# Will this change to a Trainium2 kernel pass its check?

The kernel runs 3 model parts in a row (falcon3, mt5d, qwen306) on the 8 cores of one Trainium2 chip. It is written with Tile and Bass and kept as a source tree under src/, which a build step joins into one file. The check builds it, runs it in the instruction-level simulator with the race detector on, and compares the outputs with a reference. The source before the change passes.

## The change

~~~diff
--- a/src/falcon3/front.py
+++ b/src/falcon3/front.py
@@ -92,9 +92,9 @@
     token_factors(k)
     project(k, "q", 4, 0)
     project(k, "k", 5, 0)
+    q = project(k, "q", 4, 1)
     turn_tables(k)
     k.c.turn_cols(k, k.bank[0], p.xT_in[0])
-    q = project(k, "q", 4, 1)
     kk = project(k, "k", 5, 1)
     p.q_in = turn(k, 4, p.q, q)
     p.k_in = turn(k, 5, p.k, kk)
--- a/src/schedule.py
+++ b/src/schedule.py
@@ -39,11 +39,13 @@
         memory.turn(k)
         warm(k, 4, 4)
         memory.project(k)
+        warm(k, 4, 10)
     for t in range(2):
         with Section(k):
             if t == 0:
                 k.w.hold_sent(p.mix[1])
                 load.gate_up(k, 0, "up")
+                load.gate_up(k, 1, "gate")
             wo.run(k, t)
         wo.send(k, t)
     with Section(k):
@@ -57,7 +59,8 @@
     with Section(k):
         k.w.hold_sent(p.x1g[1])
         ffn.start(k, 1)
-        for group in (1, 2, 3):
+        load.gate_up(k, 1, "up")
+        for group in (2, 3):
             load.gate_up(k, group)
         load.down(k)
         ffn.finish(k, lambda: tables(k, SILU))
@@ -74,6 +77,7 @@
     with Section(k):
         k.w.hold_sent(p.cv2)
         m_load.first(k)
+        m_load.second(k)
         qkv.begin(k, reduce.add_up(k, 0, 6, 4, k.V))
         qkv.mask(k)
         down.product(k, (13,))
@@ -88,8 +92,6 @@
         qkv.query(k, "wq", h, 4)
         warm(k, 7, 10)
     with Section(k):
-        k.w.hold_for(*p.v_all)
-        m_load.second(k)
         m_load.third(k)
         m_attention.run(k)
         out.add_to_x(k, "wo", 7)
~~~

## Review

The diff moves calls between Sections in src/schedule.py: the gate load of group 1 moves earlier, m_load.second moves ahead, and k.w.hold_for(*p.v_all) is dropped. This look, from the diff, asks which sections surround each moved call and what precedes them on the engines.

~~~text
$ cat -n src/schedule.py | sed -n '1,80p'
1	from src.common.consts import Consts
2	from src.common.exchange import Exchange
3	from src.common.kernel import Kernel
4	from src.common.lines import Section
5	from src.common.norms import Columns
6	from src.common.warm import warm
7	from src.falcon3 import attention, down, ffn, front, load, plan, reduce, wo
8	from src.mt5d import attention as m_attention, cross, ffn as m_ffn, load as m_load, memory, out, plan as m_plan, qkv, reduce as m_reduce
9	from src.qwen306 import attention as q_attention, cache, ffn as q_ffn, load as q_load, plan as q_plan, qkv as q_qkv
10	LN_EXP, SILU, GELU = "natural_log_exp_and_others", "silu_and_others", "gelu_apprx_tanh_and_others"
11	def tables(k, name):
12	    k.act.preload_act_table_set(name)
13	def falcon3(k):
14	    p = k.f
15	    with Section(k):
16	        tables(k, LN_EXP)
17	        k.rank = k.pe.partition_id()
18	        load.x(k)
19	        k.c.make(k)
20	        load.gain(k)
21	        load.turn_rows(k)
22	        k.c.load(k)
23	        k.c.load_core(k)
24	        load.qkv(k)
25	        load.wo(k)
26	        m_load.memory(k)
27	        load.gate_up(k, 0, "gate")
28	        k.c.make_rest(k)
29	        front.run(k, attention.start)
30	        front.own_x(k)
31	        warm(k, 7, 2)
32	        attention.first(k)
33	        k.section.uses("PVAG", *k.c.all)
34	    attention.send(k, 0)
35	    with Section(k):
36	        attention.second(k)
37	    attention.send(k, 1)
38	    with Section(k):
39	        memory.turn(k)
40	        warm(k, 4, 4)
41	        memory.project(k)
42	    for t in range(2):
43	        with Section(k):
44	            if t == 0:
45	                k.w.hold_sent(p.mix[1])
46	                load.gate_up(k, 0, "up")
47	            wo.run(k, t)
48	        wo.send(k, t)
49	    with Section(k):
50	        wo.squares(k)
51	        wo.residual(k)
52	        warm(k, 4, 20)
53	    wo.send_squares(k)
54	    wo.send_residual(k)
55	    with Section(k):
56	        ffn.start(k, 0)
57	    with Section(k):
58	        k.w.hold_sent(p.x1g[1])
59	        ffn.start(k, 1)
60	        for group in (1, 2, 3):
61	            load.gate_up(k, group)
62	        load.down(k)
63	        ffn.finish(k, lambda: tables(k, SILU))
64	        down.first(k)
65	        down.product(k, (4, 5))
66	        k.G.wait(p.down_in[7])
67	    memory.send(k)
68	    down.send(k, 0, 6)
69	def mt5d(k):
70	    p = k.m
71	    with Section(k):
72	        tables(k, LN_EXP)
73	        down.product(k, range(6, 13))
74	    with Section(k):
75	        k.w.hold_sent(p.cv2)
76	        m_load.first(k)
77	        qkv.begin(k, reduce.add_up(k, 0, 6, 4, k.V))
78	        qkv.mask(k)
79	        down.product(k, (13,))
80	        h = p.norm.end(k.bank[5], p.h[:])
~~~

Those lines showed the order to line 80: the gate load of group 1 moves ahead of wo.run, and m_load.second ahead of the query sections. From k.w and the loads in the diff, the question is where hold_for, hold_sent, gate_up and second are defined and called.

~~~text
$ grep -rnE 'hold_for|hold_sent|def gate_up|def second|def third|class .*Stream|v_all|cv2|def uses|def warm|def project|def turn_tables|def turn_cols' src
src/schedule.py:45:                k.w.hold_sent(p.mix[1])
src/schedule.py:58:        k.w.hold_sent(p.x1g[1])
src/schedule.py:75:        k.w.hold_sent(p.cv2)
src/schedule.py:91:        k.w.hold_for(*p.v_all)
src/schedule.py:131:        k.w.hold_sent(k.m.hn)
src/schedule.py:133:        k.w.hold_sent(k.m.next)
src/schedule.py:178:    into = (*f.mix_all, *f.x1_all, f.ssq_all, f.x1_own, f.part_in, m.k_all, *m.v_all, m.ck_all, m.cv_all, m.h_all, m.part_in, m.next_in, q.sum1, q.sum2)
src/qwen306/qkv.py:18:def project(k, h):
src/common/warm.py:1:def warm(k, bank, count):
src/common/lines.py:34:    def uses(self, engines, *tensors):
src/common/stream.py:3:class Stream:
src/common/stream.py:17:    def hold_sent(self, tensor):
src/common/stream.py:21:    def hold_for(self, *tensors):
src/common/consts.py:74:    def turn_cols(self, k, bank, free):
src/mt5d/cross.py:55:    k.section.uses("P", p.q, p.ck_all, p.cv_all, p.cv_tail, *p.cp, *p.cpT, p.mix, k.c.ident)
src/mt5d/plan.py:14:        self.cv2 = X.take("m_cv2", [32, 384], BF16, (F_ATT, F_DOWN))
src/mt5d/plan.py:17:        self.cv_all = D.take("m_cv_all", [128, 8, 384], BF16, (F_FFN, M_CROSS))
src/mt5d/plan.py:28:        self.v_all = [B.take(f"m_v_all{u}", [96, 768], BF16, (M_QKV, M_SELF)) for u in range(2)]
src/mt5d/memory.py:15:def project(k):
src/mt5d/memory.py:25:    for t, n, dst, bank in ((0, 128, p.cv, 7), (1, 32, p.cv2, 5)):
src/mt5d/memory.py:32:    k.section.uses("VA", p.ck, p.cv, p.cv2, k.bank[5], k.bank[6], k.bank[7])
src/mt5d/memory.py:36:    k.x.gather(p.cv_all[:], p.cv[:], "R p f -> S p R f")
src/mt5d/memory.py:37:    k.x.gather(k.tail_all[:, :], p.cv2[:], "R p f -> S (R p) f")
src/mt5d/memory.py:48:    return k.m.cv_all[:, 4 * (h // 6) + tile, 64 * (h % 6):64 * (h % 6) + 64]
src/mt5d/attention.py:47:            mm = k.pe.matmul(out, p.v_all[u][:, 64 * h:64 * h + 64], p.pT[g][:, u, 32 * i:32 * i + 32], start=u == 0, stop=u == 1, skip_group_check=True)
src/mt5d/attention.py:50:    k.section.uses("P", p.q, p.k_all, *p.v_all, *p.p, *p.pT, p.mix, k.c.ident)
src/mt5d/load.py:20:def second(k):
src/mt5d/load.py:22:def third(k):
src/mt5d/qkv.py:35:        k.x.gather(p.v_all[u][:], p.v[12 * u:12 * u + 12, :], "R p f -> S (R p) f", block=u == 1)
src/falcon3/front.py:44:def turn_tables(k):
src/falcon3/front.py:59:def project(k, name, bank, h):
src/falcon3/front.py:69:def project_v(k, h):
src/falcon3/attention.py:51:def second(k):
src/falcon3/ffn.py:16:def gate_up(k, m, t, group):
src/falcon3/load.py:31:def gate_up(k, group, which="gate up"):
~~~

The grep placed Stream and both holds at src/common/stream.py:3-24 and the loads in src/falcon3/load.py and src/mt5d/load.py. From hold_for in the diff, the question is what the holds emit and how a streamed load gets a queue, a slot and a wait.

~~~text
$ cat -n src/common/stream.py | sed -n '1,40p'
1	from src.common.lines import Counter
2	DEPTH = 4
3	class Stream:
4	    def __init__(self, k):
5	        self.k, self.line = k, k.S
6	        self.slots = [Counter(k, f"w{i}") for i in range(DEPTH)]
7	        self.i = 0
8	    def load(self, tensor, dst, src):
9	        slot = self.slots[self.i % DEPTH]
10	        self.i += 1
11	        self.line.wait((slot, slot.n))
12	        mark = slot.up(self.line.eng.dma_start(out=dst, in_=src), 16)
13	        self.k.section.finish(mark, tensor)
14	        return mark
15	    def hold(self, *marks):
16	        self.line.wait(*marks)
17	    def hold_sent(self, tensor):
18	        sp = self.line.eng
19	        sp.clobber_nop([sp.lower_ap(tensor[:])])
20	        self.k.section.uses("P", tensor)
21	    def hold_for(self, *tensors):
22	        sp = self.line.eng
23	        sp.keepalive_nop([sp.lower_ap(t[:]) for t in tensors])
24	        self.k.section.uses("P", *tensors)
25	class Batch:
26	    def __init__(self, k, name, engine):
27	        self.k, self.count, self.tensors, self.engine = k, Counter(k, name), {}, engine
28	    def load(self, tensor, dst, src):
29	        self.count.up(self.engine.dma_start(out=dst, in_=src), 16)
30	        self.tensors[id(tensor)] = tensor
31	    def close(self):
32	        mark = (self.count, self.count.n)
33	        self.k.section.finish(mark, *self.tensors.values())
34	        return mark
~~~

From the same grep, src/mt5d/load.py:20 defines the moved second. The question is which destination tiles and which queue it and third use.

~~~text
$ cat -n src/mt5d/load.py | sed -n '1,40p'
1	def plain(k, name, source, pieces=1):
2	    dst = getattr(k.m, name)
3	    src = k.ins["mt5d_" + source].rearrange("(k p) n -> p k n", p=128)
4	    n = dst.shape[1] // pieces
5	    k.m.w_in[name] = [k.w.load(dst, dst[:, n * i:n * i + n], src[:, n * i:n * i + n]) for i in range(pieces)]
6	def paired(k, name, source, pieces=1):
7	    dst = getattr(k.m, name)
8	    src = k.ins["mt5d_" + source].rearrange("(c p m) n -> p c (m n)", p=128, m=2)
9	    rows, n = dst[:].rearrange("p (c m) n -> p c (m n)", m=2), 3 // pieces
10	    k.m.w_in[name] = [k.w.load(dst, rows[:, n * i:n * i + n], src[:, n * i:n * i + n]) for i in range(pieces)]
11	def memory(k):
12	    p, ins = k.m, k.ins
13	    p.w_in["mem"] = [k.w.load(p.mem, p.mem[:, 0, :], ins["mt5d_mem"][0:128, :]),
14	                     k.w.load(p.mem, p.mem[0:32, 1, :], ins["mt5d_mem"][128:160, :])]
15	    paired(k, "wck", "w_ck")
16	    paired(k, "wcv", "w_cv")
17	def first(k):
18	    for n in "kvq":
19	        paired(k, "w" + n, "w_" + n, 3)
20	def second(k):
21	    plain(k, "wo", "w_o", 3)
22	def third(k):
23	    paired(k, "wcq", "w_cq", 3)
24	def fourth(k):
25	    plain(k, "wco", "w_co", 3)
26	    paired(k, "gate", "w_gate")
27	    paired(k, "up", "w_up")
28	    plain(k, "down", "w_down")
~~~

Stream.load calls the wait of k.S with one of four slot counters before each DMA; hold_sent and hold_for emit nops on tensors; second loads k.m.wo in three pieces. From dst = getattr(k.m, name), the question is where src/mt5d/plan.py places wo and v_all and what phases they span.

~~~text
$ cat -n src/mt5d/plan.py | sed -n '1,65p'
1	from src.common.arena import BF16, F32
2	from src.common.stages import F_ATT, F_DOWN, F_DOWN2, F_FFN, F_FFN2, F_FRONT, M_CO, M_CROSS, M_FFN, M_MID, M_OUT, M_QKV, M_SELF, Q_ATT, Q_QKV
3	class Plan:
4	    def __init__(self, a):
5	        self.w_in = {}
6	        D = a.region("D")
7	        self.mem = D.take("m_mem", [128, 2, 768], BF16, (F_FRONT, F_ATT))
8	        self.memT = D.take("m_memT", [128, 6, 160], BF16, (F_FRONT, F_ATT))
9	        self.wck = D.take("m_wck", [128, 6, 384], BF16, (F_FRONT, F_ATT))
10	        self.wcv = D.take("m_wcv", [128, 6, 384], BF16, (F_FRONT, F_ATT))
11	        X = a.region("X")
12	        self.ck = X.take("m_ck", [128, 3, 160], BF16, (F_ATT, F_DOWN))
13	        self.cv = X.take("m_cv", [128, 384], BF16, (F_ATT, F_DOWN))
14	        self.cv2 = X.take("m_cv2", [32, 384], BF16, (F_ATT, F_DOWN))
15	        D = a.region("D")
16	        self.ck_all = D.take("m_ck_all", [128, 8, 480], BF16, (F_FFN, M_CROSS))
17	        self.cv_all = D.take("m_cv_all", [128, 8, 384], BF16, (F_FFN, M_CROSS))
18	        self.cv_tail = D.take("m_cv_tail", [128, 768], BF16, (F_FFN, M_CROSS))
19	        A = a.region("A")
20	        for n, last in (("wq", M_QKV), ("wk", M_QKV), ("wv", M_QKV), ("wo", M_MID), ("wcq", M_MID)):
21	            setattr(self, n, A.take("m_" + n, [128, 6, 768], BF16, (F_FFN, last)))
22	        B = a.region("B0")
23	        self.wco = B.take("m_wco", [128, 6, 768], BF16, (F_FFN2, M_CO))
24	        self.gate = B.take("m_gate", [128, 6, 256], BF16, (F_FFN2, M_FFN))
25	        self.up = B.take("m_up", [128, 6, 256], BF16, (F_FFN2, M_FFN))
26	        self.down = B.take("m_down", [128, 2, 768], BF16, (F_FFN2, M_FFN))
27	        self.k_all = B.take("m_k_all", [128, 8, 144], BF16, (M_QKV, M_SELF))
28	        self.v_all = [B.take(f"m_v_all{u}", [96, 768], BF16, (M_QKV, M_SELF)) for u in range(2)]
29	        self.h_all = B.take("m_h_all", [128, 8, 144], BF16, (M_CO, M_FFN))
30	        self.part_in = B.take("m_part_in", [128, 8, 144], BF16, (M_FFN, Q_ATT))
31	        self.next_in = B.take("m_next_in", [128, 8, 96], BF16, (M_FFN, Q_QKV))
32	        S = a.region("S", 4, 4)
33	        live = (F_DOWN2, Q_ATT)
34	        self.x = S.take("m_x", [128, 6, 32], F32, live)
35	        self.h = S.take("m_h", [128, 6, 32], BF16, live)
36	        self.hg = S.take("m_hg", [128, 6, 32], F32, live)
37	        self.sq = S.take("m_sq", [128, 6, 32], BF16, live)
38	        self.r = S.take("m_r", [128, 32], F32, live)
39	        self.q = S.take("m_q", [128, 6, 32], BF16, live)
40	        self.mix = S.take("m_mix", [128, 6, 32], BF16, live)
41	        self.mask = S.take("m_mask", [128, 192], F32, live)
42	        self.small = S.take("m_small", [128, 16], F32, live)
43	        S = a.region("S", 13, 8)
44	        self.k = S.take("m_k", [128, 6, 24], BF16, (M_QKV, M_SELF))
45	        self.v = S.take("m_v", [32, 768], BF16, (M_QKV, M_SELF))
46	        self.s = [S.take(f"m_s{i}", [128, 192], F32, (M_SELF, M_SELF)) for i in range(3)]
47	        self.p = [S.take(f"m_p{i}", [128, 192], BF16, (M_SELF, M_SELF)) for i in range(3)]
48	        self.pT = [S.take(f"m_pT{i}", [96, 2, 128], BF16, (M_SELF, M_SELF)) for i in range(3)]
49	        S = a.region("S", 13, 8)
50	        self.cp = [S.take(f"m_cp{i}", [128, 640], BF16, (M_CROSS, M_CROSS)) for i in range(3)]
51	        self.cpT = [S.take(f"m_cpT{i}", [128, 5, 128], BF16, (M_CROSS, M_CROSS)) for i in range(3)]
52	        E = a.region("E", 8, 8)
53	        self.hn = E.take("m_hn", [128, 6, 24], BF16, (M_CO, M_FFN))
54	        self.hid = E.take("m_hid", [128, 2, 192], BF16, (M_FFN, M_FFN))
55	        self.g = [E.take(f"m_g{i}", [128, 192], F32, (M_FFN, M_FFN)) for i in range(2)]
56	        self.part = E.take("m_part", [128, 8, 6, 24], BF16, (M_FFN, Q_ATT))
57	        self.next = E.take("m_next", [128, 6, 16], BF16, (M_FFN, Q_ATT))
58	        self.y1T = E.take("m_y1T", [128, 6, 24], BF16, (M_OUT, Q_ATT))
59	        self.y1r = E.take("m_y1r", [24, 768], BF16, (M_OUT, Q_ATT))
~~~

src/mt5d/plan.py lines 20-21 place wo fourth in region A, live from F_FFN to M_MID, and line 28 places v_all in B0 from M_QKV. From the gate_up, mix and x1g names of the diff, the question is which Falcon tiles src/falcon3/plan.py places in region A, and which tiles the gate and up groups fill.

~~~text
$ cat -n src/falcon3/plan.py | sed -n '1,75p'
1	from src.common.arena import BF16, F32
2	from src.common.stages import F_ATT, F_DOWN, F_DOWN2, F_FFN, F_FFN2, F_FRONT, F_WO, F_WO2, M_QKV, M_SELF
3	EARLY = (F_FRONT, F_FRONT)
4	class Plan:
5	    def __init__(self, a):
6	        self.ffn_in = {}
7	        A = a.region("A")
8	        self.x_rows = A.take("f_x_rows", [128, 2, 2048], BF16, EARLY)
9	        self.xT = A.take("f_xT", [128, 16, 256], BF16, EARLY)
10	        self.wq, self.wk, self.wv = (A.take(f"f_w{n}", [128, 16, 256], BF16, EARLY) for n in "qkv")
11	        self.wo = A.take("f_wo", [128, 16, 256], BF16, (F_FRONT, F_WO2))
12	        self.gate, self.up = (a.region(f"B{i}").take(f"f_{n}", [128, 16, 1024], BF16, (F_FRONT, F_FFN)) for i, n in enumerate(("gate", "up")))
13	        self.down = a.region("C").take("f_down", [128, 8, 2048], BF16, (F_FRONT, M_QKV))
14	        E = a.region("E")
15	        self.mix_all = [E.take(f"f_mix_all{t}", [128, 8, 256], BF16, (F_ATT, F_WO2)) for t in range(2)]
16	        self.x1_all = [E.take(f"f_x1_all{t}", [128, 8, 256], BF16, (F_WO, F_FFN2)) for t in range(2)]
17	        self.x1_own = E.take("f_x1_own", [128, 8, 64], BF16, (F_WO2, M_SELF))
18	        self.ssq_all = E.take("f_ssq_all", [8, 256], F32, (F_WO, F_FFN))
19	        self.part_in = a.region("E", 0).take("f_part_in", [128, 8, 512], BF16, (F_DOWN, M_SELF))
20	        self.part = a.region("E", 8).take("f_part", [128, 8, 512], BF16, (F_DOWN, M_QKV))
21	        self.junk = a.region("E", 8).take("f_junk", [128, 2048], BF16, EARLY)
22	        S = a.region("S", 0, 8)
23	        self.q, self.k, self.v = (S.take(f"f_{n}", [128, 2, 256], BF16, (F_FRONT, F_ATT)) for n in "qkv")
24	        self.mix = [S.take(f"f_mix{t}", [128, 256], BF16, (F_ATT, F_WO2)) for t in range(2)]
25	        self.x_ownT = S.take("f_x_ownT", [128, 2, 256], BF16, (F_FRONT, F_WO2))
26	        self.rbc = S.take("f_rbc", [128, 256], F32, (F_FRONT, F_FFN2))
27	        self.small = S.take("f_small", [128, 16], F32, (F_FRONT, F_FFN))
28	        F = a.region("S", 8, 9)
29	        self.t1, self.t2 = (F.take(f"f_t{i}", [128, 2, 256], F32, EARLY) for i in (1, 2))
30	        self.cos, self.sin = (F.take(f"f_{n}", [128, 256], F32, EARLY) for n in ("cos", "sin"))
31	        self.cos_rows, self.sin_rows = (F.take(f"f_{n}_rows", [128, 2, 128], BF16, EARLY) for n in ("cos", "sin"))
32	        self.diag = F.take("f_diag", [128, 2, 128], F32, EARLY)
33	        self.gain, self.gain_raw = F.take("f_gain", [128, 16], F32, EARLY), F.take("f_gain_raw", [128, 16], BF16, EARLY)
34	        W = a.region("S", 8, 8)
35	        self.x1f = [W.take(f"f_x1f{t}", [128, 2, 128], F32, (F_WO, F_FFN)) for t in range(2)]
36	        self.x1g = [W.take(f"f_x1g{t}", [128, 256], BF16, (F_WO, F_FFN)) for t in range(2)]
37	        self.sq = [W.take(f"f_sq{t}", [128, 256], BF16, (F_WO, F_WO2)) for t in range(2)]
38	        self.x1b = W.take("f_x1b", [128, 8, 64], BF16, (F_WO, F_FFN))
39	        self.ssq = W.take("f_ssq", [1, 256], F32, (F_WO, F_FFN))
40	        self.diag2 = W.take("f_diag2", [128, 2, 128], F32, (F_WO, F_FFN))
41	        T = a.region("S", 17, 4)
42	        self.s = [T.take(f"f_s{t}", [128, 256], F32, (F_ATT, F_ATT)) for t in range(2)]
43	        self.p = [T.take(f"f_p{t}", [128, 256], BF16, (F_ATT, F_ATT)) for t in range(2)]
44	        self.pT = [T.take(f"f_pT{t}", [128, 2, 128], BF16, (F_ATT, F_ATT)) for t in range(2)]
45	        self.hid = a.region("S", 0).take("f_hid", [128, 8, 256], BF16, (F_FFN, M_QKV))
46	        self.act = [a.region("S", 4 + 3 * t).take(f"f_act{t}", [128, 256], F32, (F_FFN, F_FFN2)) for t in range(2)]
47	        self.glu = [a.region("S", 16 + 2 * t).take(f"f_glu{t}", [128, 2, 256], F32, (F_FFN, F_FFN2)) for t in range(2)]
48	        Y = a.region("S", 8, 5)
49	        self.y0T = Y.take("f_y0T", [128, 16, 32], BF16, (F_DOWN, M_SELF))
50	        self.y0r = Y.take("f_y0r", [32, 2048], BF16, (F_DOWN, M_SELF))
~~~

By src/falcon3/plan.py lines 8-11 region A holds Falcon tiles marked EARLY ahead of f_wo at 5 x 8192 = 40960 bytes, while m_wo spans 27648 to 36864, so m_wo misses f_wo. Gate and up lie in B0 and B1. From the diff's front hunk, the question is which banks project, turn_tables, turn_cols and turn write.

~~~text
$ cat -n src/falcon3/front.py | sed -n '40,112p'
40	    for t in range(2):
41	        k.A.wait(p.x_in[t], ssq)
42	        ssq = k.A.up(k.act.activation(p.junk[:], p.x_rows[:, t, :], ACT.Square, accum_out=p.small[:, t:t + 1]))
43	    p.factors_in = norms.rsqrt(k, p.small[:, 0:2], p.small[:, 0:2], DIM, ssq)
44	def turn_tables(k):
45	    p, c = k.f, k.c
46	    k.P.wait(c.ones_in, p.xT_in[2])
47	    for t, bank in enumerate((7, 2)):
48	        rows = norms.across(k, p.rbc[:, 128 * t:128 * t + 128], p.small[:, t:t + 1], p.diag, k.bank[bank], t, p.factors_in)
49	    b = k.bank[3].bitcast(BF16)
50	    k.P.wait(c.rows_in, p.xT_in[3])
51	    for i, src in enumerate((p.cos_rows, p.sin_rows)):
52	        for t in range(2):
53	            full = k.pe.transpose(b[:, 256 * i + 128 * t:256 * i + 128 * t + 128], src[:, t, :], c.ident[:])
54	    k.V.wait(k.P.up(full), rows)
55	    for i, out in enumerate((p.cos, p.sin)):
56	        for t in range(2):
57	            last = k.dve.tensor_tensor(out[:, t::2], b[:, 256 * i + 128 * t:256 * i + 128 * t + 128], p.rbc[:, t::2], ALU.mult)
58	    p.turn_ready = k.V.up(last)
59	def project(k, name, bank, h):
60	    p = k.f
61	    w = getattr(p, "w" + name)
62	    k.P.wait(p.w_in[name][h])
63	    for j in range(8 * h, 8 * h + 8):
64	        k.P.wait(p.xT_in[j // 4])
65	        for m in range(2):
66	            mm = k.pe.matmul(k.bank[bank][:, 256 * m:256 * m + 256], w[:, j, 128 * m:128 * m + 128], p.xT[:, j, :],
67	                             start=j == 0 and m == 0, stop=j == 15, skip_group_check=True)
68	    return k.P.up(mm)
69	def project_v(k, h):
70	    p = k.f
71	    k.P.wait(p.w_in["v"][h])
72	    for j in range(8 * h, 8 * h + 8):
73	        for t in range(2):
74	            mm = k.pe.matmul(k.bank[6][:, 256 * t:256 * t + 256], p.xT[:, j, 128 * t:128 * t + 128], p.wv[:, j, :],
75	                             start=j == 0 and t == 0, stop=j == 15, skip_group_check=True)
76	    return k.P.up(mm)
77	def turn(k, bank, out, full):
78	    p = k.f
79	    b = k.bank[bank][:].rearrange("p (h n) -> p h n", h=2)
80	    k.V.wait(full, p.turn_ready)
81	    k.dve.tensor_tensor(p.t1[:], b, p.cos[:].unsqueeze(1).to_broadcast([128, 2, 256]), ALU.mult)
82	    both = k.V.up(k.dve.tensor_tensor(p.t2[:], b, p.sin[:].unsqueeze(1).to_broadcast([128, 2, 256]), ALU.mult))
83	    k.V.wait(both)
84	    k.dve.tensor_tensor(out[:, 0, :], p.t1[:, 0, :], p.t2[:, 1, :], ALU.subtract)
85	    done = k.V.up(k.dve.tensor_tensor(out[:, 1, :], p.t1[:, 1, :], p.t2[:, 0, :], ALU.add))
86	    k.V.wait(done)
87	    return done
88	def run(k, between):
89	    p = k.f
90	    warm(k, 7, 5)
91	    transpose_x(k)
92	    token_factors(k)
93	    project(k, "q", 4, 0)
94	    project(k, "k", 5, 0)
95	    turn_tables(k)
96	    k.c.turn_cols(k, k.bank[0], p.xT_in[0])
97	    q = project(k, "q", 4, 1)
98	    kk = project(k, "k", 5, 1)
99	    p.q_in = turn(k, 4, p.q, q)
100	    p.k_in = turn(k, 5, p.k, kk)
101	    project_v(k, 0)
102	    between(k)
103	    k.A.wait(project_v(k, 1))
104	    for t in range(2):
105	        v = k.act.activation(p.v[:, t, :], k.bank[6][:, 256 * t:256 * t + 256], ACT.Copy, scale=p.small[:, t:t + 1])
106	    p.v_in = k.A.up(v)
107	    s = k.section
108	    s.finish(p.k_in, k.bank[5])
109	    s.finish(p.v_in, p.v)
110	    s.uses("P", p.x_rows, p.xT, p.wq, p.wk, p.wv, p.diag, p.cos_rows, p.sin_rows, p.q, p.k)
111	    s.uses("VA", p.x_rows, p.small, p.rbc, p.t1, p.t2, p.cos, p.sin, p.junk)
~~~

Project and turn show banks 4 and 5; turn_tables shows 7, 2, 3; turn_cols takes bank 0. Open hazards: P waits on w_in q half 1 blocking, a V wait whose count moved, bank 4 under the new warm. From Counter, wait and up, the question is how src/common/lines.py counts marks and what uses and finish guard.

~~~text
$ cat -n src/common/lines.py | sed -n '1,65p'
1	class Counter:
2	    def __init__(self, k, name):
3	        self.sem, self.n, self.base = k.tc.alloc_semaphore(name), 0, 0
4	        k.counters.append(self)
5	    def up(self, ins, by=1):
6	        ins.then_inc(self.sem, by)
7	        self.n += by
8	        return self, self.n
9	class Line(Counter):
10	    def __init__(self, k, eng, name):
11	        super().__init__(k, name)
12	        self.eng, self.seen, self.name = eng, {}, name
13	    def wait(self, *marks):
14	        for m in marks:
15	            if m is None:
16	                continue
17	            who, n = m
18	            if n > who.base and n > self.seen.get(who, 0):
19	                self.eng.wait_ge(who.sem, n - who.base)
20	                self.seen[who] = n
21	class Section:
22	    def __init__(self, k):
23	        self.k, self.done, self.rest = k, {}, {}
24	    def __enter__(self):
25	        for c in self.k.counters:
26	            c.base = c.n
27	        self.body = self.k.tc.tile_critical(done=self.done)
28	        self.body.__enter__()
29	        self.k.section = self
30	        return self
31	    def finish(self, mark, *tensors):
32	        who, n = mark
33	        self.done.setdefault((who.sem, n - who.base), []).extend(t[:] for t in tensors)
34	    def uses(self, engines, *tensors):
35	        for t in tensors:
36	            self.rest.setdefault(id(t), (t, set()))[1].update(engines)
37	    def __exit__(self, *exc):
38	        if exc[0] is None:
39	            for c in self.k.counters:
40	                if c.n > c.base:
41	                    self.finish((c, c.n))
42	            for t, engines in self.rest.values():
43	                lines = [getattr(self.k, e) for e in engines]
44	                lines = [c for c in lines if c.n > c.base]
45	                assert lines, f"no engine of {engines} has a mark here: {t.name}"
46	                for c in lines:
47	                    self.finish((c, c.n), t)
48	        self.k.section = None
49	        return self.body.__exit__(*exc)
~~~

Counter marks are offset by a base reset at each Section entry, so a wait on a mark of an earlier Section is skipped in Line.wait and ordering rests on finish and uses. The split of group 1 across Sections therefore hangs on src/falcon3/load.py: the question is which marks gate_up stores, and where the q load stands in the stream.

~~~text
$ cat -n src/falcon3/load.py | sed -n '1,60p'
1	def x(k):
2	    p = k.f
3	    src = k.ins["falcon3_x"].rearrange("(t p) d -> p t d", p=128)
4	    p.x_in = [k.w.load(p.x_rows, p.x_rows[:, t, :], src[:, t, :]) for t in range(2)]
5	def paired(k, tensor, name, lo, hi):
6	    src = k.ins[name].rearrange("(c p m) n -> p c (m n)", p=128, m=2)
7	    dst = tensor[:].rearrange("p (c m) n -> p c (m n)", m=2)
8	    return k.w.load(tensor, dst[:, lo:hi], src[:, lo:hi])
9	def qkv(k):
10	    p = k.f
11	    p.w_in = {"q": [], "k": [], "v": []}
12	    for names in ("qk", "v"):
13	        for h in range(2):
14	            for n in names:
15	                w = getattr(p, "w" + n)
16	                src = k.ins["falcon3_w_" + n].rearrange("(p kt) n -> p kt n", kt=16)
17	                p.w_in[n].append(k.w.load(w, w[:, 8 * h:8 * h + 8, :], src[:, 8 * h:8 * h + 8, :]))
18	def gain(k):
19	    p, b = k.f, k.batch[0]
20	    b.load(p.gain_raw, p.gain_raw[:], k.ins["falcon3_g_a"].rearrange("(p kt) -> p kt", p=128))
21	    k.V.wait(b.close())
22	    p.gain_in = k.V.up(k.dve.tensor_copy(p.gain[:], p.gain_raw[:]))
23	    k.section.uses("VA", p.gain, p.gain_raw)
24	def turn_rows(k):
25	    p, b = k.f, k.batch[1]
26	    for dst, name in ((p.cos_rows, "falcon3_cos"), (p.sin_rows, "falcon3_sin")):
27	        b.load(dst, dst[:], k.ins[name].rearrange("(p t) d -> p t d", t=2))
28	def wo(k):
29	    for h in range(2):
30	        paired(k, k.f.wo, "falcon3_w_o", 4 * h, 4 * h + 4)
31	def gate_up(k, group, which="gate up"):
32	    p = k.f
33	    for n in which.split():
34	        p.ffn_in.setdefault(group, []).append(paired(k, getattr(p, n), "falcon3_w_" + n, 2 * group, 2 * group + 2))
35	def down(k):
36	    src = k.ins["falcon3_w_down"].rearrange("(k p) n -> p k n", p=128)
37	    k.f.down_in = [k.w.load(k.f.down, k.f.down[:, j, :], src[:, j, :]) for j in range(8)]
~~~

gate_up appends each mark to ffn_in[group], and a split load leaves the gate mark in an earlier Section; qkv, f_wo and gate 0 all pass through k.w in order. From the added warm(k, 4, 10), the question is what src/mt5d/memory.py does with bank 4 before it.

~~~text
$ cat -n src/mt5d/memory.py | sed -n '1,50p'
1	from src.common.arena import BF16
2	from src.common.tokens import pairs
3	def turn(k):
4	    p, c = k.m, k.c
5	    p.memT_in = []
6	    k.P.wait(*p.w_in["mem"])
7	    for t, n, bank, line, copy in ((0, 128, 7, k.V, k.dve.tensor_copy), (1, 32, 6, k.A, k.act.copy)):
8	        b = k.bank[bank].bitcast(BF16)
9	        for j in range(6):
10	            full = k.pe.transpose(b[:, n * j:n * j + n], p.mem[0:n, t, pairs(j)], c.ident[0:n, 0:n])
11	        line.wait(k.P.up(full))
12	        p.memT_in.append(line.up(copy(p.memT[:, :, 128 * t:128 * t + n], b[:, 0:6 * n].rearrange("p (j n) -> p j n", j=6))))
13	    k.section.uses("P", p.mem, p.memT, c.ident)
14	    k.section.uses("VA", k.bank[6], k.bank[7])
15	def project(k):
16	    p = k.m
17	    k.P.wait(*p.memT_in, *p.w_in["wck"], *p.w_in["wcv"])
18	    b = k.bank[6]
19	    for m in range(3):
20	        for j in range(6):
21	            mm = k.pe.matmul(b[:, 160 * m:160 * m + 160], p.wck[:, j, 128 * m:128 * m + 128], p.memT[:, j, :],
22	                             start=m == 0 and j == 0, stop=j == 5, skip_group_check=True)
23	    k.V.wait(k.P.up(mm))
24	    k.V.up(k.dve.tensor_copy(p.ck[:], b[:, 0:480].rearrange("p (m n) -> p m n", m=3)))
25	    for t, n, dst, bank in ((0, 128, p.cv, 7), (1, 32, p.cv2, 5)):
26	        b = k.bank[bank]
27	        for j in range(6):
28	            mm = k.pe.matmul(b[0:n, 0:384], p.memT[:, j, 128 * t:128 * t + n], p.wcv[:, j, :], start=j == 0, stop=j == 5)
29	        k.A.wait(k.P.up(mm))
30	        k.A.up(k.act.copy(dst[:], b[0:n, 0:384]))
31	    k.section.uses("P", p.wck, p.wcv, p.memT)
32	    k.section.uses("VA", p.ck, p.cv, p.cv2, k.bank[5], k.bank[6], k.bank[7])
33	def send(k):
34	    p = k.m
35	    k.x.gather(p.ck_all[:], p.ck[:].rearrange("p m n -> p (m n)"), "R p f -> S p R f")
36	    k.x.gather(p.cv_all[:], p.cv[:], "R p f -> S p R f")
37	    k.x.gather(k.tail_all[:, :], p.cv2[:], "R p f -> S (R p) f")
38	def tail(k):
39	    p = k.m
40	    k.sp.dma_start(out=p.cv_tail[:].rearrange("p (a f) -> p a f", a=2), in_=k.tail_all[:, :].rearrange("(a p) f -> p a f", a=2))
41	def keys(k, h, lo, hi):
42	    m, i = h // 2, h % 2
43	    a, j = m // 3, m % 3
44	    return k.m.ck_all[64 * i:64 * i + 64, 4 * a:4 * a + 4, 160 * j + lo:160 * j + hi]
45	def values(k, h, tile):
46	    if tile == 4:
47	        return k.m.cv_tail[:, 64 * h:64 * h + 64]
48	    return k.m.cv_all[:, 4 * (h // 6) + tile, 64 * (h % 6):64 * (h % 6) + 64]
~~~

src/mt5d/memory.py writes banks 5, 6 and 7, not 4, so warm meets no live result there in that function. From gate_up(k, m, t, group) in the earlier grep, the question is what src/falcon3/ffn.py waits on before reading group 1, and in which Section the first read of f_gate falls.

~~~text
$ cat -n src/falcon3/ffn.py | sed -n '1,60p'
1	from src.common import norms
2	from src.common.kernel import ACT, ALU
3	from src.falcon3.config import DIM
4	def factor_columns(k):
5	    p = k.f
6	    b = k.bank[7]
7	    for t in range(2):
8	        mm = k.pe.matmul(b[:, 256 + t:257 + t], p.ssq_all[:, 128 * t:128 * t + 128], k.c.ones_f[0:8, 0:1], start=True, stop=True)
9	    p.factors_in = norms.rsqrt(k, p.small[:, 12:14], b[:, 256:258], DIM, k.P.up(mm))
10	def factor_rows(k):
11	    p, rows = k.f, []
12	    for t in range(2):
13	        k.P.wait(*rows)
14	        rows.append(norms.across(k, p.rbc[:, 128 * t:128 * t + 128], p.small[:, 12 + t:13 + t], p.diag2, k.bank[7], t, p.factors_in))
15	    return rows
16	def gate_up(k, m, t, group):
17	    p = k.f
18	    for i, w in enumerate((p.gate, p.up)):
19	        out = k.bank[m][:, 256 * i + 128 * t:256 * i + 128 * t + 128]
20	        for j in range(4 * group, 4 * group + 4):
21	            mm = k.pe.matmul(out, w[:, j, 128 * m:128 * m + 128], p.x1_all[t][:, j // 2, 128 * (j % 2):128 * (j % 2) + 128],
22	                             start=i == 0 and j == 0 and t == 0, stop=j == 15, skip_group_check=True)
23	    return mm
24	def unit(k, m, full):
25	    p = k.f
26	    g, act = p.glu[m % 2], p.act[m % 2]
27	    last = p.hid_in[m - 2] if m >= 2 else None
28	    k.V.wait(full, *p.rows, last)
29	    scaled = k.V.up(k.dve.tensor_tensor(g[:], k.bank[m][:].rearrange("p (i n) -> p i n", i=2),
30	                                        p.rbc[:].unsqueeze(1).to_broadcast([128, 2, 256]), ALU.mult))
31	    k.A.wait(scaled, last)
32	    p.bank_free[m] = scaled
33	    return k.A.up(k.act.activation(act[:], g[:, 0, :], ACT.Silu))
34	def close(k, m, act_in):
35	    p = k.f
36	    k.V.wait(act_in)
37	    return k.V.up(k.dve.tensor_tensor(p.hid[:, m, :], p.act[m % 2][:], p.glu[m % 2][:, 1, :], ALU.mult))
38	def start(k, t):
39	    p = k.f
40	    k.P.wait(*p.ffn_in[0])
41	    for m in range(7):
42	        mm = gate_up(k, m, t, 0)
43	    k.P.up(mm)
44	    k.section.uses("P", p.gate, p.up, p.x1_all[t], *k.bank[0:7])
45	def finish(k, behind):
46	    p, acts = k.f, []
47	    p.hid_in, p.bank_free = [], {}
48	    factor_columns(k)
49	    for group in (1, 2, 3):
50	        k.P.wait(*p.ffn_in[group])
51	        for m in range(8):
52	            if group == 1 and m == 7:
53	                p.rows = factor_rows(k)
54	                behind()
55	                k.P.wait(*p.rows)
56	                for t in range(2):
57	                    gate_up(k, 7, t, 0)
58	            gate_up(k, m, 0, group)
59	            mm = gate_up(k, m, 1, group)
60	            if group == 3:
~~~

ffn.start calls k.P.wait on ffn_in[0], whose marks are from earlier Sections, and finish calls it on ffn_in[1] to ffn_in[3]; gate_up reads f_gate first in start(k, 0), three Sections after the one that now issues group 1's gate load. Still open is the added warm(k, 4, 10): the question is what src/common/warm.py reads, writes and marks at the Section end.

~~~text
$ cat -n src/common/warm.py | sed -n '1,20p'
1	def warm(k, bank, count):
2	    k.P.wait(k.c.zero_in)
3	    for _ in range(count):
4	        mm = k.pe.matmul(k.bank[bank][:], k.c.zero[:, 0:128], k.c.zero[:], start=True, stop=True)
5	    k.P.up(mm)
6	    k.section.uses("P", k.c.zero, k.bank[bank])
~~~

src/common/warm.py lines 3-6 read k.c.zero, write the named bank, raise P and list both tensors, so the added warm leaves a closing mark. Those lines do not show what Tile does with a mark of an earlier Section, nor schedule.py lines 81-110, which stay unread. The question is whether the check agrees.

## Verdict

1. The change moves the second q half ahead of turn_tables, adds ten warm matmuls, advances group 1's gate load, m_load.second, and drops a hold. 2. front.py:59-68: the q half waits on w_in and xT_in, both independent of turn_tables; bank 4 is not among turn_tables' 7, 2, 3 or bank 0, and turn still waits on q and turn_ready. P marks are counted as emitted, so no wait takes a wrong count. 3. warm.py:3-6 writes bank 4, raises P and lists the bank; memory.py:15-32 uses 5, 6, 7. 4. load.py:31-34 gives group 1 slices of f_gate's middle axis apart from group 0. ffn_in[1]'s gate mark then does not exceed the Section base, so lines.py:18 skips it. stream.py:13 registers f_gate with finish, which likely makes Tile hold the first PE reader. 5. plan.py:20-21: m_wo lies at 27648-36864 in A, over EARLY f_wk and f_wv, below f_wo at 40960. front.py:110 lists their P reads. Its mark also crosses a Section and likely rests on finish. 6. stream.py:21-24: hold_for put a nop on k.S and is no PE wait; attention.py:50 lists k_all beside v_all, although the hold named v_all alone, so PE ordering likely comes from Tile. Open: Tile's handling of cross-Section marks was not read; it weighs most and likely holds. 7. Outcome: passes.

Forecast: passes.

## The check

~~~text
tile_stack_falcon3_mt5d_qwen306.py: 41 modules, 1692 lines
Relative error of output 0 in the simulator: 4.502e-03
Relative error of output 1 in the simulator: 7.182e-03
Relative error of output 2 in the simulator: 7.093e-03
1 passed
~~~

## What the pass rests on

The check passed, so the question left open, whether Tile carries a mark across Sections, has the answer that the changed loads are ordered, though not by what. Stream.load's finish feeds the done argument of tile_critical in lines.py. The question is where the libraries define what done does with a tensor it does not list.

~~~text
$ grep -rnE 'def tile_critical|done=|done:|`done`' lib/concourse
(library or docs, not printed)
~~~

The grep pointed to lib/concourse/tile_rust.pyi lines 849-854, the signature of tile_critical, and to line 1127, its boundary instructions. From there the question is what the text at 849 says of a tensor listed in done, and of one that done omits.

~~~text
$ cat -n lib/concourse/tile_rust.pyi | sed -n '846,925p'
(library or docs, not printed)
~~~

The stub at lib/concourse/tile_rust.pyi line 849 gives only the signature and does not say what an omitted tensor does. lib/concourse/tile_autobufs_cs.py line 418, from the earlier grep, speaks of omissions. The question is whether docs/ states how a tensor absent from done is guarded.

~~~text
$ grep -rnE 'done=|tile_critical' docs
(library or docs, not printed)
~~~

The grep pointed to docs/trainium-docs/programming-models/02-tile.md lines 118-160: a Section's body is raw, values in done count from the entry, and omitted tensors fall under a special rule at line 160. The question is what line 149 onward says of waits inside and after the body.

~~~text
$ cat -n docs/trainium-docs/programming-models/02-tile.md | sed -n '133,172p'
(library or docs, not printed)
~~~

Lines 151-160 of 02-tile.md answer the question: code after a body waits for the listed value of a tile where it depends on the use that the body made of it; where done omits a tensor written in the context or placed by alloc_sbuf_tensor_at, the drains stay in use. This patch lists f_gate at up group 0's mark instead of group 1's own. The question is whether the check then finds the read of group 1 unordered.

The change issues the gate load of group 1 one or more Sections before ffn.finish reads it, where Line.wait skips its old mark. The order then rests on Stream.load listing f_gate in done at that load's own mark. The patch lists it at the mark of up group 0, which stands on the slot before it. PE would then wait for up 0 and up 1 but not for gate 1, so the group 1 matmuls in ffn.finish should race with the DMA into f_gate.

~~~diff
--- a/src/common/stream.py
+++ b/src/common/stream.py
@@ -10,7 +10,7 @@
         self.i += 1
         self.line.wait((slot, slot.n))
         mark = slot.up(self.line.eng.dma_start(out=dst, in_=src), 16)
-        self.k.section.finish(mark, tensor)
+        self.k.section.finish(getattr(self, "listed", None) or mark, tensor)
         return mark
     def hold(self, *marks):
         self.line.wait(*marks)
--- a/src/schedule.py
+++ b/src/schedule.py
@@ -45,7 +45,9 @@
             if t == 0:
                 k.w.hold_sent(p.mix[1])
                 load.gate_up(k, 0, "up")
+                k.w.listed = p.ffn_in[0][1]
                 load.gate_up(k, 1, "gate")
+                k.w.listed = None
             wo.run(k, t)
         wo.send(k, t)
     with Section(k):
~~~

Data race: the build succeeds, and the race detector likely stops the run with a RaceCondition on f_gate between the DMA write of group 1 and a PE matmul that reads it in ffn.finish.

~~~text
tile_stack_falcon3_mt5d_qwen306.py: 41 modules, 1694 lines
Relative error of output 0 in the simulator: 4.502e-03
Relative error of output 1 in the simulator: 7.182e-03
Relative error of output 2 in the simulator: 7.093e-03
1 passed
~~~

The check passed, so listing f_gate at up 0's mark opened no race that it found; another order covers group 1, likely the stream's later up 1 load on which PE waits. The next candidate comes from the front hunk: the wait in project on w_in for q half 1, now ahead of turn_tables. The question is whether that wait alone holds PE back.

The change puts q half 1 ahead of turn_tables and turn_cols, so slices 8 to 15 of f_wq's middle axis are read earlier in PE's order. Inside a Section Tile adds no wait between instructions, so project's wait on w_in in front.py line 62 must hold PE until that DMA has landed. The patch drops it for q half 1 alone. Earlier PE waits cover q and k half 0, loaded before it in load.py lines 12-17, and the k half 1 wait follows later. The matmuls should read f_wq unordered with the load.

~~~diff
--- a/src/falcon3/front.py
+++ b/src/falcon3/front.py
@@ -59,7 +59,8 @@
 def project(k, name, bank, h):
     p = k.f
     w = getattr(p, "w" + name)
-    k.P.wait(p.w_in[name][h])
+    if (name, h) != ("q", 1):
+        k.P.wait(p.w_in[name][h])
     for j in range(8 * h, 8 * h + 8):
         k.P.wait(p.xT_in[j // 4])
         for m in range(2):
~~~

Data race: the build succeeds, and the run stops with a RaceCondition on f_wq between the q half 1 DMA and a PE matmul; less likely, an uninitialized read of f_wq comes first.

~~~text
tile_stack_falcon3_mt5d_qwen306.py: 41 modules, 1693 lines
E   concourse.bass_interp.WorkerRaceCondition: Worker process crashed during simulation: 1 (exit code 1), 2 (exit code 1), 3 (exit code 1), 4 (exit code 1), 5 (exit code 1), 6 (exit code 1), 7 (exit code 1), 8 (exit code 1)
E   Worker 1 raised bass_rust.RaceCondition: Single-core race (core 0)
E   READ(timed_kernel/f_wq_110) without proper synchronization with prior op WRITE(timed_kernel/f_wq_110) that updates w0 to 32, but this READ only waited on w0 >= 16. The prior op is SDMA packets on HWDGE queue of SP (qSPDynamicHW) engines 0,1,2,3,4,5,6,7,8,9,10,11,12,13,14,15 (#4 on engine 0).
E   Prior Instruction I-315 :  SP DMACopy wait:S[w0]>=16 out=[dt.bfloat16@timed_kernel/f_wq_110_set+2048:[[4096, 128], [1, 2048]]] in=[dt.bfloat16@falcon3_w_q_set+2048:[[4096, 128], [1, 2048]]] queue=qSPDynamicHW mode=Copy oob_is_err=True cce_op=AluOpType.bypass single_packet=False ant_dge_precooked=True  update:S[w0]+=16 layer=timed_kernel
E   Current Instruction I-467 :  PE Matmult wait:S[dve]>=10 out=[dt.float32@bank4_set:[[512, 128], [1, 256]]] in=[dt.bfloat16@timed_kernel/f_xT_109_set+2048:[[4096, 128], [1, 256]], dt.bfloat16@timed_kernel/f_wq_110_set+2048:[[4096, 128], [1, 128]]] start_tensor_calc=False stop_tensor_calc=False tile_size=(128, 128) tile_position=(0, 0)  layer=timed_kernel
E   Prior WRITE AP: PhysicalAccessPattern(ap=[[4096, 128], [1, 2048]], offset=2048, dtype=dt.bfloat16, dynamic_ap_info=None, memref='timed_kernel/f_wq_110', memsetref='timed_kernel/f_wq_110_set', shape_register=None, bass_ap=None)
E   Current READ AP: PhysicalAccessPattern(ap=[[4096, 128], [1, 128]], offset=2048, dtype=dt.bfloat16, dynamic_ap_info=None, memref='timed_kernel/f_wq_110', memsetref='timed_kernel/f_wq_110_set', shape_register=None, bass_ap=None)
E   Shadow view of prior WRITE:31
E   Shadow view of current READ:179
E   Prior Instruction Traceback:
E     File "test_sim_stack_falcon3_mt5d_qwen306.py", line 1161, in test_tile_stack_falcon3_mt5d_qwen306
E       _rtest()
E     File "test_sim_stack_falcon3_mt5d_qwen306.py", line 867, in test_tile_stack_falcon3_mt5d_qwen306
E       _ret = tile_stack_falcon3_mt5d_qwen306_kernel(tc, ins, outs)
E     File "src/main.py:6, in tile_stack_falcon3_mt5d_qwen306_kernel
E       schedule__run(tc, ins, outs)
E     File "src/schedule.py:183, in schedule__run
E       schedule__falcon3(k)
E     File "src/schedule.py:24, in schedule__falcon3
E       falcon3_load__qkv(k)
E     File "src/falcon3/load.py:17, in falcon3_load__qkv
E       p.w_in[n].append(k.w.load(w, w[:, 8 * h:8 * h + 8, :], src[:, 8 * h:8 * h + 8, :]))
E     File "src/common/stream.py:12, in load
E       mark = slot.up(self.line.eng.dma_start(out=dst, in_=src), 16)
E   Current Instruction Traceback:
E     File "test_sim_stack_falcon3_mt5d_qwen306.py", line 1161, in test_tile_stack_falcon3_mt5d_qwen306
E       _rtest()
E     File "test_sim_stack_falcon3_mt5d_qwen306.py", line 867, in test_tile_stack_falcon3_mt5d_qwen306
E       _ret = tile_stack_falcon3_mt5d_qwen306_kernel(tc, ins, outs)
E     File "src/main.py:6, in tile_stack_falcon3_mt5d_qwen306_kernel
E       schedule__run(tc, ins, outs)
E     File "src/schedule.py:183, in schedule__run
E       schedule__falcon3(k)
E     File "src/schedule.py:29, in schedule__falcon3
E       falcon3_front__run(k, falcon3_attention__start)
E     File "src/falcon3/front.py:96, in falcon3_front__run
E       q = falcon3_front__project(k, "q", 4, 1)
E     File "src/falcon3/front.py:67, in falcon3_front__project
E       mm = k.pe.matmul(k.bank[bank][:, 256 * m:256 * m + 256], w[:, j, 128 * m:128 * m + 128], p.xT[:, j, :],
E   caused by RuntimeError: in instruction I-467: OpDebugInfo(OpDebugInfoData { op_name: None, tensorizer_id: None, filename: Some("tile_stack_falcon3_mt5d_qwen306.py"), lineno: Some(588), bass_funcname: Some("falcon3_front__project"), kernel_name: Some("test_tile_stack_falcon3_mt5d_qwen306:timed_kernel"), 
E   (The other workers' errors are in this exception's `raised`, and on stderr.)
1 failed
~~~

## Why

In src/falcon3/front.py, project waits on p.w_in[name][h] before its matmuls, and with that wait q half 1 held ahead of turn_tables. With the wait dropped for q half 1 alone, the run raised RaceCondition: PE read f_wq having waited only for w0 >= 16, while the SP load updates w0 to 32. The runs do not isolate what orders the moved gate 1 and m_wo loads, nor why the dropped hold and the added warm do no harm.

The first try slipped in resting group 1's order on f_gate's listing at its own mark: with f_gate listed at up 0's mark instead, the check passed, and that run does not show which order covers the read.

In these runs the q half 1 matmuls held behind project's wait on their own load and raced without it.

Read before the verdict: src/schedule.py:1-80, src/common/stream.py:1-40, src/mt5d/load.py:1-40, src/mt5d/plan.py:1-65, src/falcon3/plan.py:1-75, src/falcon3/front.py:40-112, src/common/lines.py:1-65, src/falcon3/load.py:1-60, src/mt5d/memory.py:1-50, src/falcon3/ffn.py:1-60, src/common/warm.py:1-20.
